# Will this change to a Trainium2 kernel pass its check?

The kernel runs 4 model parts in a row (eva02, gmlpl, whispd, pythia410) on the 8 cores of one Trainium2 chip. It is written with Tile and Bass and kept as a source tree under src/, which a build step joins into one file. The check builds it, runs it in the instruction-level simulator with the race detector on, and compares the outputs with a reference. The source before the change passes.

## The change

~~~diff
--- a/src/eva02/attention.py
+++ b/src/eva02/attention.py
@@ -6,8 +6,9 @@
 from src.eva02 import config as c
 HALF = c.TOKENS // 2
 class Pipeline:
-    def __init__(self, env, p, k, wave, warmers=0):
+    def __init__(self, env, p, k, wave, warmers=0, beside=None):
         self.env, self.nc, self.p, self.k, self.w = env, env.nc, p, k, p.w[wave]
+        self.beside = beside
         self.warmers = warmers
         self.units = [(slot, h) for slot in c.WAVES[wave] for h in range(c.HEADS)]
         self.n = len(self.units)
@@ -91,7 +92,7 @@
                 self.maximum(0)
                 self.exponential(0)
                 self.scores(1)
-                warm(self.env, self.s, self.k, 8)
+                self.beside(self.s) if self.beside else warm(self.env, self.s, self.k, 6)
             if r + 1 < self.n:
                 self.maximum(r + 1)
                 self.exponential(r + 1)
--- a/src/eva02/steps.py
+++ b/src/eva02/steps.py
@@ -7,7 +7,7 @@
 from src.eva02 import ffn, front, own
 def project(env, k, p):
     pairs, a = env.arena.pairs, env.arena
-    w, wb = p.w["a"], p.w["b"]
+    w = p.w["a"]
     with Section(env, "eva_front") as s:
         warm(env, s, k, 12)
         tabs = front.Tables(env, s, p, k)
@@ -18,31 +18,36 @@
         tabs.turn(ready)
         kr = front.Rotation(env, s, p, p.raw[:], p.kk[:], slice(0, c.TOKENS), a.pair(2, front.HALF), p.turnsin[0][:])
         qa = front.Rotation(env, s, p, w.raw[:], w.q[:], slice(0, 256), a.bank(3, 256), p.turnsin[1][:, :256])
-        qb = front.Rotation(env, s, p, wb.raw[:], wb.q[:], slice(256, 640), a.bank(1, 384), p.turnsin[0][:, :384])
         qa.swap(qraw, ready)
         kr.swap(raw, ready)
-        qbraw = front.queries(env, s, p, wb, 0, raw, None)
         kr.cosine(raw, tabs.done, on_pool=True)
         qa.cosine(qraw, tabs.done)
         qa.sine()
         kr.sine()
         qa.add()
         kr.add()
-        vdone = front.values(env, s, p, tabs.copied, ready)
-        qb.swap(qbraw)
-        qb.cosine(qbraw, tabs.done)
-        qb.sine(kr.done)
-        qb.add()
         s.keep(kr.done, p.raw, p.kk)
         s.keep(qa.done, w.raw, w.q)
-        s.keep(qb.done, wb.raw, wb.q)
-        s.keep(s.now("pe"), p.ht, p.wk, p.wq, p.wv, p.rot, k.ident)
-        s.keep(vdone, p.v, pairs[3], pairs[4])
-        s.keep([qb.read, qbraw], pairs[0])
+        s.keep(s.now("pe"), p.ht, p.wk, p.wq, p.rot, k.ident)
+        s.keep(raw, pairs[0])
         s.keep([qa.read, qraw], pairs[1])
         s.keep(kr.read, pairs[2])
-        s.keep(qb.done, *p.turnsin, p.cos, p.sin, p.cols.cols)
-        s.keep(vdone, p.cols.cols, p.bq8)
+        s.keep(tabs.copied, pairs[3])
+        s.keep(ready, pairs[3], pairs[4])
+        s.keep(s.now("dve"), *p.turnsin, p.cos, p.sin, p.cols.cols, p.rot, p.bq8)
+def late_projections(env, s, p, k, pipe):
+    a, wb = env.arena, p.w["b"]
+    vdone = front.values(env, s, p, None, None)
+    qbraw = front.queries(env, s, p, wb, 4, None, None)
+    qb = front.Rotation(env, s, p, wb.raw[:], wb.q[:], slice(256, 640), a.bank(5, 384), p.turnsin[0][:, :384])
+    qb.swap(qbraw)
+    qb.cosine(qbraw, None)
+    qb.sine()
+    qb.add()
+    pipe.mixed[-1], pipe.copied[-2], pipe.copied[-1], s.bank7 = vdone, qbraw, qb.read, vdone
+    s.keep(qb.done, wb.raw, wb.q, p.turnsin[0], p.cos, p.sin)
+    s.keep(s.now("pe"), p.ht, p.wq, p.wv, p.rot)
+    s.keep([vdone, qbraw], p.v, p.bq8)
 def columns(env, k, *sets):
     with Section(env, "columns") as s:
         free = None
--- a/src/schedule.py
+++ b/src/schedule.py
@@ -32,7 +32,8 @@
 TO_DRAM = "R (b a) d -> S b (R a) d"
 def program(env, k, stream, e, g, w, q):
     ea, eb, ga, gb = e.w["a"], e.w["b"], g.w["a"], g.w["b"]
-    pa, pb = Pipeline(env, e, k, "a", 2), Pipeline(env, e, k, "b", 2)
+    pb = Pipeline(env, e, k, "b", 2)
+    pa = Pipeline(env, e, k, "a", 2, lambda s: eva.late_projections(env, s, e, k, pa))
     e.cols2.clear(env)
     w.cols.clear(env)
     eload.first(env, e, stream)
@@ -40,13 +41,13 @@
     eload.second(env, e, stream)
     wload.source(env, w, stream)
     eva.project(env, k, e)
-    eva.columns(env, k, e.cols2, w.cols)
     Source(env, w, k, env.fill)
     eload.third(env, e, stream)
     gload.weights(env, g, stream)
     with meet(env, "a", ea.land[:]) as m:
         eva.attend(env, pa)
         m.scatter(ea.part[:], a=16)
+    eva.columns(env, k, e.cols2, w.cols)
     k.select(env)
     with meet(env, "a", ea.rows[:]) as m:
         eva.attend(env, pb, 3)
~~~

## Review

The diff moves the value and wave-b query projections out of eva.project into late_projections, which runs inside the attention Pipeline. From src/eva02/attention.py, named in the diff: how are mixed and copied waited on?

~~~text
$ cat -n src/eva02/attention.py | sed -n '1,80p'
1	from concourse.mybir import AluOpType as Alu
2	from concourse.mybir import ActivationFunctionType as Act
3	from src.common.env import AX
4	from src.common.section import wait
5	from src.common.warm import warm
6	from src.eva02 import config as c
7	HALF = c.TOKENS // 2
8	class Pipeline:
9	    def __init__(self, env, p, k, wave, warmers=0):
10	        self.env, self.nc, self.p, self.k, self.w = env, env.nc, p, k, p.w[wave]
11	        self.warmers = warmers
12	        self.units = [(slot, h) for slot in c.WAVES[wave] for h in range(c.HEADS)]
13	        self.n = len(self.units)
14	        self.round, self.turn, self.pair_of = 0, 0, []
15	    def use(self, s):
16	        self.s = s
17	        self.scored, self.top, self.expd, self.normed, self.turned, self.copied, self.valued = ({} for _ in range(7))
18	        self.mixed, self.freed = {}, [None, None]
19	        return self
20	    def take(self):
21	        pair, self.turn = self.turn % 2, self.turn + 1
22	        return pair, self.freed[pair]
23	    def give(self, pair, tick):
24	        self.freed[pair] = tick
25	    def scores(self, u):
26	        slot, h = self.units[u]
27	        nc, p, rows = self.nc, self.p, slice(64 * h, 64 * h + 64)
28	        pair, free = self.take()
29	        self.pair_of.append(pair)
30	        ps = self.env.arena.pair(pair, HALF)
31	        wait(nc.tensor, free)
32	        for i in range(2):
33	            mm = nc.tensor.matmul(ps[:, i, :], lhsT=self.w.q[rows, u // 2 * 128:(u // 2 + 1) * 128], rhs=p.kk[rows, i * HALF:(i + 1) * HALF], start=True, stop=True)
34	        t = self.scored[u] = self.s.pe(mm)
35	        self.s.keep(t, self.w.q, p.kk, self.env.arena.pairs[pair])
36	    def maximum(self, u):
37	        nc, p, pair = self.nc, self.p, self.pair_of[u]
38	        wait(nc.vector, self.scored.get(u), self.expd.get(u - 2))
39	        t = self.top[u] = self.s.dve(nc.vector.tensor_reduce(out=p.neg[u % 2][:], in_=self.env.arena.pair(pair, HALF), axis=AX.XY, op=Alu.max, negate=True))
40	        self.s.keep(t, p.neg[u % 2], self.env.arena.pairs[pair])
41	    def exponential(self, u):
42	        nc, p, pair, i = self.nc, self.p, self.pair_of[u], u % 2
43	        wait(nc.scalar, self.top.get(u), self.turned.get(u - 2))
44	        t = self.expd[u] = self.s.act(nc.scalar.activation(out=p.p[i][:].rearrange("p (i n) -> p i n", i=2), in_=self.env.arena.pair(pair, HALF), func=Act.Exp, bias=p.neg[i][:], accum_out=p.sum[i][:]))
45	        self.give(pair, t)
46	        self.s.keep(t, p.neg[i], p.p[i], p.sum[i], self.env.arena.pairs[pair])
47	    def normalize(self, u):
48	        nc, p, i = self.nc, self.p, u % 2
49	        wait(nc.vector, self.expd.get(u))
50	        wait(nc.vector, self.s.dve(nc.vector.reciprocal(p.sum[i][:], p.sum[i][:])))
51	        t = self.normed[u] = self.s.dve(nc.vector.tensor_scalar(out=p.p[i][:], in0=p.p[i][:], scalar1=p.sum[i][:], scalar2=None, op0=Alu.mult))
52	        self.s.keep(t, p.p[i], p.sum[i])
53	    def transpose(self, u):
54	        nc, p = self.nc, self.p
55	        pt = self.env.arena.bank16(4 + u % 2, c.TOKENS)
56	        wait(nc.tensor, self.normed.get(u), self.copied.get(u - 2))
57	        for j in range(c.SLOTS):
58	            mm = nc.tensor.transpose(pt[:, j * 128:(j + 1) * 128], p.p[u % 2][:, j * 128:(j + 1) * 128], self.k.ident[:])
59	        t = self.turned[u] = self.s.pe(mm)
60	        self.s.keep(t, p.p[u % 2], self.k.ident, self.env.arena.pairs[2])
61	    def copy(self, u):
62	        nc, p, i = self.nc, self.p, u % 2
63	        pt = self.env.arena.bank16(4 + i, c.TOKENS)
64	        if u % 3 == 0 or self.env.fill.left:
65	            wait(nc.vector, self.turned.get(u), self.valued.get(u - 2))
66	            t = self.s.dve(nc.vector.tensor_copy(p.pt[i][:], pt))
67	        else:
68	            wait(nc.scalar, self.turned.get(u), self.valued.get(u - 2))
69	            t = self.s.act(nc.scalar.copy(p.pt[i][:], pt))
70	        self.copied[u] = t
71	        self.s.keep(t, p.pt[i], self.env.arena.pairs[2])
72	    def values(self, u):
73	        slot, h = self.units[u]
74	        nc, p, rows, w = self.nc, self.p, slice(64 * h, 64 * h + 64), self.w
75	        mix = self.env.arena.bank(6, 128)
76	        wait(nc.tensor, self.copied.get(u), self.mixed.get(u // 2 - 1))
77	        for j in range(c.SLOTS):
78	            mm = nc.tensor.matmul(mix[rows, :], lhsT=p.v[:, j, rows], rhs=p.pt[u % 2][:, j * 128:(j + 1) * 128], start=j == 0, stop=j == c.SLOTS - 1)
79	        t = self.valued[u] = self.s.pe(mm)
80	        self.s.keep(t, p.v, p.pt[u % 2], self.env.arena.pairs[3])
~~~

The call sits after scores(1); take() alternates pairs 0 and 1, transposes use banks 4 and 5 and wait on copied.get(u-2), and values use bank 6 and wait on mixed.get(u//2-1). From late_projections in the diff to src/eva02/front.py: which banks, waits and engines do values, queries and Rotation use?

~~~text
$ cat -n src/eva02/front.py | sed -n '88,165p'
88	def keys_queries(env, s, p, w, ready):
89	    nc, a = env.nc, env.arena
90	    ps, pq = a.pair(0, HALF), a.bank(2, w.n * 128)
91	    t0 = w.slots[0] * 128
92	    for kt in range(c.KT):
93	        wait(nc.tensor, ready[:3], ready[kt])
94	        for h in range(2):
95	            mm = nc.tensor.matmul(ps[:, h, :], lhsT=p.wk[:, kt, :], rhs=p.ht[:, kt, h * HALF:(h + 1) * HALF], start=kt == 0, stop=kt == c.KT - 1)
96	        if kt == c.KT - 1:
97	            t = s.pe(mm)
98	        mm = nc.tensor.matmul(pq, lhsT=p.wq[:, kt, :], rhs=p.ht[:, kt, t0:t0 + w.n * 128], start=kt == 0, stop=kt == c.KT - 1)
99	    wait(nc.scalar, t)
100	    raw = s.act(nc.scalar.activation(out=p.raw[:].rearrange("p (h n) -> p h n", h=2), in_=ps, func=Act.Identity, bias=p.cols("b_k")))
101	    wait(nc.vector, s.pe(mm))
102	    qraw = s.dve(nc.vector.tensor_scalar(out=w.raw[:], in0=pq, scalar1=p.cols("b_q"), scalar2=0.125, op0=Alu.add, op1=Alu.mult))
103	    return raw, qraw
104	class Rotation:
105	    def __init__(self, env, s, p, src, dst, cols, ps, tmp):
106	        self.env, self.s, self.p, self.src, self.dst, self.cols, self.ps, self.tmp = env, s, p, src, dst, cols, ps, tmp
107	        self.two = len(ps.shape) == 3
108	    def view(self, t):
109	        return t.rearrange("p (h n) -> p h n", h=2) if self.two else t
110	    def swap(self, raw, free=None):
111	        nc = self.env.nc
112	        wait(nc.tensor, raw, free)
113	        if self.two:
114	            for h in range(2):
115	                mm = nc.tensor.matmul(self.ps[:, h, :], lhsT=self.p.rot[:], rhs=self.src[:, h * HALF:(h + 1) * HALF], start=True, stop=True)
116	        else:
117	            mm = nc.tensor.matmul(self.ps, lhsT=self.p.rot[:], rhs=self.src, start=True, stop=True)
118	        self.swapped = self.s.pe(mm)
119	    def cosine(self, raw, tables, on_pool=False):
120	        nc = self.env.nc
121	        engine, mark = (nc.gpsimd, self.s.pool) if on_pool else (nc.vector, self.s.dve)
122	        wait(engine, raw, tables)
123	        self.first = mark(engine.tensor_tensor(out=self.dst, in0=self.src, in1=self.p.cos[:, self.cols], op=Alu.mult))
124	    def sine(self, before=None):
125	        nc = self.env.nc
126	        wait(nc.vector, self.swapped, before)
127	        self.read = self.s.dve(nc.vector.tensor_tensor(out=self.view(self.tmp), in0=self.ps, in1=self.view(self.p.sin[:, self.cols]), op=Alu.mult))
128	    def add(self):
129	        wait(self.env.nc.vector, self.first, self.read)
130	        self.done = self.s.dve(self.env.nc.vector.tensor_tensor(out=self.dst, in0=self.dst, in1=self.tmp, op=Alu.add))
131	        return self.done
132	def queries(env, s, p, w, bank, free, ready):
133	    nc = env.nc
134	    t0, n = w.slots[0] * 128, w.n * 128
135	    ps = env.arena.bank(bank, n)
136	    wait(nc.tensor, free, ready)
137	    for kt in range(c.KT):
138	        mm = nc.tensor.matmul(ps, lhsT=p.wq[:, kt, :], rhs=p.ht[:, kt, t0:t0 + n], start=kt == 0, stop=kt == c.KT - 1)
139	    wait(nc.scalar, s.pe(mm))
140	    return s.act(nc.scalar.activation(out=w.raw[:], in_=ps, func=Act.Identity, scale=0.125, bias=p.bq8[:]))
141	def values(env, s, p, free, ready):
142	    nc, a = env.nc, env.arena
143	    wait(nc.tensor, free, ready)
144	    for i in range(c.SLOTS):
145	        ps = a.bank(6 + i // 4, 512)[:, (i % 4) * 128:(i % 4 + 1) * 128]
146	        for kt in range(c.KT):
147	            mm = nc.tensor.matmul(ps, lhsT=p.ht[:, kt, i * 128:(i + 1) * 128], rhs=p.wv[:, kt, :], start=kt == 0, stop=kt == c.KT - 1)
148	        if i == 3:
149	            t = s.pe(mm)
150	    wait(nc.scalar, t)
151	    a1 = s.act(nc.scalar.copy(p.v[:, 0:4, :].rearrange("p i e -> p (i e)"), a.bank(6)))
152	    wait(nc.scalar, s.pe(mm))
153	    return s.act(nc.scalar.copy(p.v[:, 4, :], a.bank(7, 128)))
~~~

queries uses the given bank and copies on scalar; Rotation runs a matmul with p.rot on the tensor engine, multiplies by p.cos on vector or gpsimd and by p.sin on vector; values fills banks 6 and 7 from p.ht and p.wv and copies on scalar. The earlier lines did not show the loop, so from the diff's hunk: what runs before and after the call?

~~~text
$ cat -n src/eva02/attention.py | sed -n '80,135p'
80	        self.s.keep(t, p.v, p.pt[u % 2], self.env.arena.pairs[3])
81	        if h == 1:
82	            i = u // 2
83	            wait(nc.scalar, t)
84	            t = self.mixed[i] = self.s.act(nc.scalar.activation(out=w.mixt[:, i * 128:(i + 1) * 128], in_=mix, func=Act.Identity, bias=p.cols("b_v")))
85	            self.s.keep(t, w.mixt, p.cols.cols, self.env.arena.pairs[3])
86	    def run(self, rounds):
87	        for _ in range(rounds):
88	            r, self.round = self.round, self.round + 1
89	            if r == 0:
90	                self.scores(0)
91	                self.maximum(0)
92	                self.exponential(0)
93	                self.scores(1)
94	                warm(self.env, self.s, self.k, 8)
95	            if r + 1 < self.n:
96	                self.maximum(r + 1)
97	                self.exponential(r + 1)
98	            if r + 2 < self.n:
99	                self.scores(r + 2)
100	            self.env.fill.put(self.s) or warm(self.env, self.s, self.k, self.warmers)
101	            if r < self.n:
102	                self.normalize(r)
103	                self.transpose(r)
104	            if 0 <= r - 1 < self.n:
105	                self.copy(r - 1)
106	                self.values(r - 1)
107	    def out(self, i):
108	        nc, p, w, s = self.nc, self.p, self.w, self.s
109	        pair, free = self.take()
110	        ps = self.env.arena.pair(pair)
111	        wait(nc.tensor, self.mixed.get(i), free)
112	        for h in range(2):
113	            mm = nc.tensor.matmul(ps[:, h, :], lhsT=w.mixt[:, i * 128:(i + 1) * 128], rhs=p.wo[:, h * 512:(h + 1) * 512], start=True, stop=True)
114	        t = s.pe(mm)
115	        wait(nc.vector, t)
116	        a = s.dve(nc.vector.tensor_copy(w.part[:, i, 0:512], ps[:, 0, :]))
117	        wait(nc.scalar, t)
118	        b = s.act(nc.scalar.copy(w.part[:, i, 512:1024], ps[:, 1, :]))
119	        self.give(pair, [a, b])
120	        s.keep(t, w.mixt, p.wo)
121	        s.keep([a, b], w.part, self.env.arena.pairs[pair])
122	    def finish(self):
123	        self.run(self.n + 1 - self.round)
124	        for i in range(self.w.n):
125	            self.out(i)
~~~

Because late_projections in the diff now uses p.ht, p.wq, p.wv, p.cos, p.sin, p.rot, bq8, turnsin and raw later than before: where does src/ declare these tiles?

~~~text
$ grep -rnE 'turnsin|bq8|\bwv\b|\bht\b|\brot\b|\braw\b|\bwq\b' src/eva02/plan.py
11:        self.ht = t("e_ht", [128, c.KT, c.TOKENS])
12:        self.wk, self.wq, self.wv = (t(f"e_w{n}", [128, c.KT, c.COLS]) for n in "kqv")
17:        self.raw = t("e_rawk", [128, c.TOKENS])
19:        self.turnsin = [t("e_turnsin0", [128, c.TOKENS])]
33:        self.rot = t("e_rot", [128, 128])
34:        self.turnsin.append(t("e_turnsin1", [128, 384]))
35:        self.bq8 = t("e_bq8", [128, 1], F32)
51:        self.ht = t(f"e_ht2_{w}", [128, c.KT, n * 128])
53:        self.raw = t(f"e_raw_{w}", [128, n * 128])
~~~

Lines 89 to 106 put the new call after scores(1) and before fill.put, normalize(0) and transpose(0); finish and out use take() pairs. The grep points to src/eva02/plan.py lines 11 to 35 and 51 to 53 for the late tiles. Where do these tiles lie, and who else is placed in the same memory?

~~~text
$ cat -n src/eva02/plan.py | sed -n '1,75p'
1	from src.common.arena import F32
2	from src.common.columns import Columns
3	from src.common.norm import NormBuffers, STATS
4	from src.eva02 import config as c
5	class Plan:
6	    def __init__(self, env, k):
7	        a, s = env.arena, env.src
8	        t = a["front"].take
9	        self.x = [t(f"e_x{i}", [128, c.D]) for i in range(c.SLOTS)]
10	        self.xn = [t(f"e_xn{i}", [128, c.D]) for i in range(c.SLOTS)]
11	        self.ht = t("e_ht", [128, c.KT, c.TOKENS])
12	        self.wk, self.wq, self.wv = (t(f"e_w{n}", [128, c.KT, c.COLS]) for n in "kqv")
13	        self.cs = t("e_cs", [128, 2, c.SLOTS, 32])
14	        self.csx = t("e_csx", [128, 2, c.SLOTS, 128])
15	        self.ga16 = t("e_ga16", [128, 2, c.KT])
16	        self.ga = t("e_ga", [128, 2, c.KT], F32)
17	        self.raw = t("e_rawk", [128, c.TOKENS])
18	        self.ln1 = [NormBuffers(a["front"], f"e_ln1_{i}", 128, c.D, k.power) for i in range(c.SLOTS)]
19	        self.turnsin = [t("e_turnsin0", [128, c.TOKENS])]
20	        a["front"].rewind()
21	        self.wgu = t("e_wgu", [128, c.KT, 2, c.FF])
22	        self.wdown = t("e_wdown", [c.FFW, c.FFK, c.D])
23	        t = a["main"].take
24	        self.brow = [None, t("e_brow1", [1, c.D])]
25	        self.bgu = t("e_bgu", [1, 2, c.FF])
26	        self.silu = [t(f"e_silu{i}", [128, c.FF]) for i in range(2)]
27	        vec = [(n, s("eva02_" + n), 128) for n in ("g_m", "b_m")] + [(n, s("eva02_" + n), c.FFW) for n in ("g_hid", "b_hid")]
28	        self.cols2 = Columns(env, a["main"], "e2", 6, vec)
29	        env.main_free = a["main"].at
30	        self.brow[0] = t("e_brow0", [1, c.D])
31	        self.cos = t("e_cos", [128, c.TOKENS])
32	        self.sin = t("e_sin", [128, c.TOKENS])
33	        self.rot = t("e_rot", [128, 128])
34	        self.turnsin.append(t("e_turnsin1", [128, 384]))
35	        self.bq8 = t("e_bq8", [128, 1], F32)
36	        self.kk = t("e_kk", [128, c.TOKENS])
37	        self.v = t("e_v", [128, c.SLOTS, c.COLS])
38	        self.neg = [t(f"e_neg{i}", [128, 1], F32) for i in range(2)]
39	        self.sum = [t(f"e_sum{i}", [128, 1], F32) for i in range(2)]
40	        self.p = [t(f"e_p{i}", [128, c.TOKENS]) for i in range(2)]
41	        self.pt = [t(f"e_pt{i}", [128, c.TOKENS]) for i in range(2)]
42	        self.wo = t("e_wo", [128, c.D])
43	        self.w = {w: Wave(env, a["wave_" + w], k, w) for w in c.WAVES}
44	        self.cols = Columns(env, a["main"], "e", 6, [(n, s("eva02_" + n), 128) for n in ("b_q", "b_k", "b_v")])
45	class Wave:
46	    def __init__(self, env, zone, k, w):
47	        t, n, own = zone.take, len(c.WAVES[w]), c.own_rows(w)
48	        self.name, self.slots, self.own, self.n = w, c.WAVES[w], own, n
49	        self.land = t(f"e_land_{w}", [128, n, c.D])
50	        self.rows = t(f"e_rows_{w}", [128, n, c.D])
51	        self.ht = t(f"e_ht2_{w}", [128, c.KT, n * 128])
52	        self.part = t(f"e_part_{w}", [128, n, c.D])
53	        self.raw = t(f"e_raw_{w}", [128, n * 128])
54	        self.q = t(f"e_q_{w}", [128, n * 128])
55	        self.mixt = t(f"e_mixt_{w}", [128, n * 128])
56	        self.xo = t(f"e_xo_{w}", [own, c.D])
57	        self.x1 = t(f"e_x1_{w}", [own, c.D], F32)
58	        self.xn = t(f"e_xn2_{w}", [own, c.D])
59	        self.ln = NormBuffers(zone, f"e_ln2_{w}", own, c.D, k.power)
60	        self.hid = t(f"e_hid_{w}", [128, n, c.FF])
61	        self.hst = t(f"e_hst_{w}", [128, n, STATS], F32)
62	        self.st_rows = t(f"e_str_{w}", [n * STATS, 128], F32)
63	        self.st_all = t(f"e_sta_{w}", [n * STATS, 8, 128], F32)
64	        self.mv = t(f"e_mv_{w}", [128, n, 2], F32)
65	        self.hidt = t(f"e_hidt_{w}", [c.FFW, c.FFK, n * 128])
66	        self.out = env.arena["link"].take(f"e_out_{w}", [own, c.D])
~~~

plan.py lines 20 to 22 rewind the front zone, from which ht, wq and wv were taken too, and place wgu and wdown from its start, and line 29 records main_free just before brow0, cos, sin, rot and bq8. From those names: who places tiles over these bytes?

~~~text
$ grep -rnE 'main_free|rewind|wgu|wdown|a\["front"\]|def third|def weights|fill\.left|bank7|pairs =|singles' src
src/gmlpl/plan.py:9:        t = a["front"].take
src/gmlpl/plan.py:10:        env.gmlp_weights = a["front"].at
src/gmlpl/plan.py:27:            a["wave_" + w].rewind()
src/gmlpl/steps.py:9:    pairs = env.arena.pairs
src/gmlpl/steps.py:19:    w, pairs = p.w[wave], env.arena.pairs
src/gmlpl/steps.py:42:    w, pairs = p.w[wave], env.arena.pairs
src/gmlpl/pieces.py:23:        wait(nc.vector, t, s.bank7)
src/gmlpl/load.py:3:def weights(env, p, stream, after=None):
src/schedule.py:94:    eva.pieces(env, len(env.fill.left))
src/schedule.py:112:        eva.pieces(env, len(env.fill.left))
src/schedule.py:147:        eva.pieces(env, len(env.fill.left))
src/common/warm.py:7:    wait(env.nc.tensor, s.bank7)
src/common/warm.py:23:            wait(self.env.nc.tensor, s.bank7)
src/common/warm.py:25:            s.bank7 = [s.bank7, t]
src/common/section.py:29:        self.lines, self.kept, self.bank7 = env.lines, {}, None
src/common/arena.py:20:    def rewind(self, to=None):
src/common/arena.py:32:        self.pairs = [nc.alloc_psum_tensor(f"banks{i}", [128, 1 + (i < 3), 512], F32) for i in range(5)]
src/whispd/plan.py:14:        self.wdown = t("w_wdown", [128, c.FK, c.D])
src/whispd/plan.py:24:        a["side"].rewind(at)
src/whispd/plan.py:31:        a["side"].rewind(at)
src/whispd/plan.py:44:        zone.rewind(env.main_free)
src/whispd/plan.py:48:        zone.rewind(at)
src/whispd/plan.py:50:        zone.rewind(at)
src/whispd/plan.py:57:        zone.rewind(at)
src/whispd/plan.py:76:        zone.rewind(start)
src/whispd/plan.py:78:        zone.rewind(start)
src/whispd/plan.py:80:        zone.rewind(start)
src/whispd/plan.py:83:        zone.rewind(start)
src/whispd/ffn.py:26:            mm = nc.tensor.matmul(ps[:, h, :], lhsT=p.hid[:, m, :], rhs=p.wdown[:, m, h * 384:(h + 1) * 384], start=m == 0, stop=m == c.FK - 1)
src/whispd/ffn.py:32:    s.keep(ticks[-1], p.hid, p.wdown)
src/whispd/load.py:18:    stream.load([(p.wup, p.wup[:], by_k(env, "up"))], [(p.wdown, p.wdown[:], by_k(env, "down"))], after=after)
src/pythia410/output.py:25:            nc.tensor.matmul(ps[:, h, :], lhsT=p.hid[:, m, :], rhs=p.wdown[:, m, h * 512:(h + 1) * 512], start=m == 0, stop=False)
src/pythia410/output.py:35:    s.keep(ticks[1], p.hid, p.wdown, p.mixt, p.wo)
src/pythia410/plan.py:9:        zone.rewind()
src/pythia410/plan.py:13:        zone.rewind(env.block_diagonal)
src/pythia410/plan.py:15:        a["front"].rewind()
src/pythia410/plan.py:16:        self.vc = a["front"].take("p_vc", [128, c.B, c.COLS])
src/pythia410/plan.py:17:        self.brow = [a["front"].take(f"p_brow{i}", [1, c.D]) for i in range(2)]
src/pythia410/plan.py:18:        assert a["front"].at <= env.gmlp_weights
src/pythia410/plan.py:20:        zone.rewind()
(65 lines in all)
~~~

The grep showed gmlpl/plan.py line 9 taking front memory after the rewound eva tiles, arena.py line 32 making five PSUM tensors (0 to 2 of two banks, 3 and 4 of one), and section.py line 29 starting bank7 as None. From section.py: what does keep turn into?

~~~text
$ cat -n src/common/section.py | sed -n '1,75p'
1	from collections import namedtuple
2	Tick = namedtuple("Tick", "line n")
3	class Line:
4	    def __init__(self, tc, name, step=1):
5	        self.sem, self.step, self.n = tc.alloc_semaphore(name), step, 0
6	    def mark(self, inst):
7	        inst.then_inc(self.sem, self.step)
8	        self.n += self.step
9	        return Tick(self, self.n)
10	    @property
11	    def now(self):
12	        return Tick(self, self.n)
13	def flat(ticks):
14	    for t in ticks:
15	        if isinstance(t, (list, tuple)) and not isinstance(t, Tick):
16	            yield from flat(t)
17	        elif t is not None:
18	            yield t
19	def wait(engine, *ticks):
20	    top = {}
21	    for t in flat(ticks):
22	        if t.n > top.get(t.line, 0):
23	            top[t.line] = t.n
24	    for line, n in top.items():
25	        engine.wait_ge(line.sem, n)
26	class Section:
27	    def __init__(self, env, name):
28	        self.env, self.name, self.done = env, name, {}
29	        self.lines, self.kept, self.bank7 = env.lines, {}, None
30	    def __enter__(self):
31	        for line in self.lines.values():
32	            line.n = 0
33	        self.guard = self.env.tc.tile_critical(name=self.name, done=self.done)
34	        self.guard.__enter__()
35	        return self
36	    def __exit__(self, *error):
37	        if error[0] is None:
38	            for (_, line), (tensor, n) in self.kept.items():
39	                self.done.setdefault((line.sem, n), []).append(tensor[:])
40	            for line in self.lines.values():
41	                if line.n:
42	                    self.done.setdefault((line.sem, line.n), [])
43	        return self.guard.__exit__(*error)
44	    def pe(self, inst):
45	        return self.lines["pe"].mark(inst)
46	    def act(self, inst):
47	        return self.lines["act"].mark(inst)
48	    def dve(self, inst):
49	        return self.lines["dve"].mark(inst)
50	    def pool(self, inst):
51	        return self.lines["pool"].mark(inst)
52	    def now(self, name):
53	        return self.lines[name].now
54	    def keep(self, ticks, *tensors):
55	        for tick in flat([ticks]):
56	            for tensor in tensors:
57	                key = tensor.name, tick.line
58	                if tick.n > self.kept.get(key, (None, 0))[1]:
59	                    self.kept[key] = tensor, tick.n
~~~

section.py lines 36 to 43 pass the kept ticks per tensor into tile_critical's done, and the last value of each used line with an empty list. Whether the rewound wgu, wdown and the gmlpl tiles after them reach the bytes of e_ht, wq and wv needs sizes. From plan.py's names: which tiles does gmlpl/plan.py take at line 9 onward?

~~~text
$ grep -rnE '^(D|KT|SLOTS|FF|FFW|FFK|TOKENS|COLS|HEADS|WAVES|[A-Z]+(, [A-Z]+)+) = |^ +self\.[a-z0-9_, ]+ = .*\bt\(f?"g_|gmlp_weights|\.load\(|tile_critical' src
src/gmlpl/config.py:2:D = 768
src/gmlpl/config.py:3:KT = D // 128
src/gmlpl/config.py:8:TOKENS = 128 * TILES
src/gmlpl/config.py:10:WAVES = {"a": (0, 1), "b": (2, 3)}
src/gmlpl/plan.py:10:        env.gmlp_weights = a["front"].at
src/gmlpl/plan.py:11:        self.win = t("g_win", [128, c.KT, 2, c.CH])
src/gmlpl/plan.py:12:        self.wout = t("g_wout", [128, c.CK, c.D])
src/gmlpl/plan.py:13:        self.wpos = t("g_wpos", [128, c.TILES, c.TOKENS])
src/gmlpl/plan.py:14:        self.wt = t("g_wt", [128, c.TILES, c.TOKENS])
src/gmlpl/plan.py:15:        self.gs = t("g_gs", [128, c.CH])
src/gmlpl/plan.py:16:        self.bs = t("g_bs", [128, c.CH])
src/gmlpl/plan.py:17:        self.v = [t(f"g_v{i}", [128, c.CH]) for i in range(c.TILES)]
src/gmlpl/plan.py:19:        self.bv = t("g_bv", [1, c.CH])
src/gmlpl/plan.py:20:        self.bpos = t("g_bpos", [1, c.TOKENS])
src/gmlpl/plan.py:21:        self.bout = t("g_bout", [1, c.D])
src/gmlpl/plan.py:35:        self.part = t(f"g_part_{w}", [128, n, c.D])
src/gmlpl/plan.py:36:        self.xn = t(f"g_xn_{w}", [c.OWN, c.D])
src/gmlpl/plan.py:37:        self.out = t(f"g_out_{w}", [c.OWN, c.D])
src/gmlpl/plan.py:39:        self.rows = t(f"g_rows_{w}", [128, n, c.D])
src/gmlpl/plan.py:40:        self.ht = t(f"g_ht_{w}", [128, c.KT, n * 128])
src/gmlpl/plan.py:41:        self.land = t(f"g_land_{w}", [128, n, c.D])
src/gmlpl/plan.py:42:        self.u = t(f"g_u_{w}", [128, c.CK, n * 128])
src/gmlpl/plan.py:43:        self.vst = t(f"g_vst_{w}", [128, n, STATS], F32)
src/gmlpl/plan.py:44:        self.st_rows = t(f"g_str_{w}", [n * STATS, 128], F32)
src/gmlpl/plan.py:45:        self.st_all = t(f"g_sta_{w}", [n * STATS, 8, 128], F32)
src/gmlpl/plan.py:46:        self.mv = t(f"g_mv_{w}", [128, n, 2], F32)
src/gmlpl/load.py:7:    stream.load([(p.wpos, p.wpos[:], s("gmlpl_w_pos0").rearrange("(i p) n -> p i n", p=128))], win, after=after)
src/gmlpl/load.py:15:    stream.load(rows, p.cols.loads(), [(p.wout, p.wout[:], s("gmlpl_w_out0").rearrange("(j p) n -> p j n", p=128))])
src/common/section.py:33:        self.guard = self.env.tc.tile_critical(name=self.name, done=self.done)
src/common/stream.py:11:        with self.env.tc.tile_critical(name="load", done=done):
src/whispd/config.py:3:D = 768
src/whispd/config.py:4:KT = D // 128
src/whispd/config.py:8:HEADS = 3
src/whispd/config.py:10:COLS = HEADS * HD
src/whispd/config.py:14:FF = 384
src/whispd/load.py:7:    stream.load(
src/whispd/load.py:13:    stream.load(
src/whispd/load.py:18:    stream.load([(p.wup, p.wup[:], by_k(env, "up"))], [(p.wdown, p.wdown[:], by_k(env, "down"))], after=after)
src/whispd/load.py:21:    stream.load([(tile, tile[:], by_k(env, name))], after=after)
src/pythia410/config.py:2:D = 1024
(64 lines in all)
~~~

gmlpl/plan.py lines 9 to 14 put g_win, g_wout, g_wpos and g_wt behind the rewound wgu and wdown; gmlpl/load.py lines 7 and 15 load g_wpos and g_wout; the eva sizes were cut off. stream.py line 11 wraps loads in a tile_critical. From there: when does a load issue, and on which queue?

~~~text
$ cat -n src/common/stream.py | sed -n '1,45p'
1	RING = 12
2	class Stream:
3	    def __init__(self, env, ring=RING):
4	        self.env = env
5	        self.sems = [env.tc.alloc_semaphore(f"load_{i}") for i in range(ring)]
6	        self.next = 0
7	        self.queues = {"sp": env.nc.sync, "act": env.nc.scalar}
8	    def load(self, *groups, queue="sp", after=None):
9	        issue = self.queues[queue]
10	        done = {}
11	        with self.env.tc.tile_critical(name="load", done=done):
12	            if after is not None:
13	                issue.keepalive_nop([issue.lower_ap(after[:])])
14	            for group in groups:
15	                sem = self.sems[self.next % len(self.sems)]
16	                self.next += 1
17	                count = 0
18	                for _, out, src in group:
19	                    issue.dma_start(out=out, in_=src).then_inc(sem, 16)
20	                    count += 16
21	                done[(sem, count)] = list({id(t): t[:] for t, _, _ in group}.values())
22	                if after is not None:
23	                    done[(sem, count)].append(after[:])
24	                    after = None
~~~

stream.py lines 11 to 21 emit each load where program order stands, on the SP queue by default, and list its tiles in tile_critical's done. So a gmlpl load emitted before eva.attend matters if its bytes reach e_ht, e_wq or e_wv. From plan.py and gmlpl/plan.py: which sizes do the config names give, and which tiles do eload.third and gload.weights load?

~~~text
$ grep -rnE '^(CH|CK|FF|FFW|FFK|D|KT|TOKENS|COLS|SLOTS|TILES|HD)\b.* = |^D, |^(D|F|E|H|T)[A-Z]*, |\bp\.(wgu|wdown|win|wout|wt)(, p\.|\[:\]\b)|def (third|weights|take|zone)' src
src/gmlpl/config.py:2:D = 768
src/gmlpl/config.py:3:KT = D // 128
src/gmlpl/config.py:4:CH = 384
src/gmlpl/config.py:5:CK = CH // 128
src/gmlpl/config.py:7:TILES = 4
src/gmlpl/config.py:8:TOKENS = 128 * TILES
src/gmlpl/pieces.py:25:        s.keep(t, *p.v[:last + 1], p.wt, p.bpos, self.k.ones)
src/gmlpl/load.py:3:def weights(env, p, stream, after=None):
src/gmlpl/load.py:6:    win = [(p.win, p.win[:, :, i, :], by_k(s("gmlpl_w_in0")[:, bass.ds(me * c.CH + i * c.INNER, c.CH)])) for i in (1, 0)]
src/gmlpl/load.py:15:    stream.load(rows, p.cols.loads(), [(p.wout, p.wout[:], s("gmlpl_w_out0").rearrange("(j p) n -> p j n", p=128))])
src/gmlpl/spatial.py:51:    s.keep(t, *p.v[:last + 1], p.wt, p.bpos, k.ones)
src/common/arena.py:10:    def take(self, name, shape, dtype=BF16):
src/whispd/config.py:3:D = 768
src/whispd/config.py:4:KT = D // 128
src/whispd/config.py:9:HD = 64
src/whispd/config.py:10:COLS = HEADS * HD
src/whispd/config.py:14:FF = 384
src/whispd/load.py:18:    stream.load([(p.wup, p.wup[:], by_k(env, "up"))], [(p.wdown, p.wdown[:], by_k(env, "down"))], after=after)
src/pythia410/config.py:2:D = 1024
src/pythia410/config.py:3:KT = D // 128
src/pythia410/config.py:6:HD = 64
src/pythia410/config.py:7:COLS = 128
src/pythia410/config.py:10:FF = 512
src/pythia410/output.py:35:    s.keep(ticks[1], p.hid, p.wdown, p.mixt, p.wo)
src/pythia410/attention.py:26:def weights(env, s, p, k, banks, ready, free=None):
src/pythia410/load.py:18:    stream.load([(p.wup, p.wup[:], by_k(env, "up"))], [(p.wdown, p.wdown[:], by_k(env, "down"))], after=after)
src/eva02/config.py:2:SLOTS = len(ORDER)
src/eva02/config.py:3:TOKENS = 128 * SLOTS
src/eva02/config.py:4:D = 1024
src/eva02/config.py:5:KT = D // 128
src/eva02/config.py:7:HD = 64
src/eva02/config.py:8:COLS = HEADS * HD
src/eva02/config.py:9:FF = 336
src/eva02/config.py:10:FFK, FFW = 3, 112
src/eva02/attention.py:20:    def take(self):
src/eva02/ffn.py:22:    s.keep(t, w.ht, p.wgu, p.bgu, k.ones)
src/eva02/load.py:21:def third(env, p, stream, after=None):
src/eva02/load.py:23:    gu = [(p.wgu, p.wgu[:, :, i, :], by_k(s("eva02_w_" + n))) for i, n in enumerate(("gate", "up"))]
src/eva02/load.py:25:    stream.load([(p.wdown, p.wdown[:], s("eva02_w_down").rearrange("(j p) n -> p j n", p=c.FFW))])
~~~

The sizes make wgu 10752 and wdown 6144 bytes per partition at two bytes each, so g_win starts at 16896, before x and xn of 20480 end if SLOTS is 5. The grep pointed to arena.py line 10 for take. From there: are tiles packed without gaps, and does take give plain allocations at fixed offsets or tracked slots?

~~~text
$ cat -n src/common/arena.py | sed -n '1,50p'
1	from concourse import mybir
2	BF16, F32, U8 = mybir.dt.bfloat16, mybir.dt.float32, mybir.dt.uint8
3	WIDTH = {BF16: 2, F32: 4, U8: 1}
4	BASE = 16512
5	TOP = 229312
6	HOME = (0, 0, 1, 1, 2, 2, 3, 4)
7	class Zone:
8	    def __init__(self, nc, name, start, end):
9	        self.nc, self.name, self.start, self.end, self.at, self.high = nc, name, start, end, start, start
10	    def take(self, name, shape, dtype=BF16):
11	        size = WIDTH[dtype]
12	        for n in shape[1:]:
13	            size *= n
14	        size = (size + 31) // 32 * 32
15	        assert self.at + size <= self.end, f"zone {self.name}: {name} needs {size} bytes, {self.end - self.at} left"
16	        tensor = self.nc.alloc_sbuf_tensor_at(name, list(shape), dtype, offset=self.at)
17	        self.at += size
18	        self.high = max(self.high, self.at)
19	        return tensor
20	    def rewind(self, to=None):
21	        self.at = self.start if to is None else to
22	class Arena:
23	    def __init__(self, nc, zones):
24	        self.nc = nc
25	        assert nc.sbuf_base <= BASE
26	        self.slab = nc.alloc_sbuf_tensor("arena", [128, TOP - nc.sbuf_base], U8)
27	        at, self.zones = BASE, {}
28	        for name, size in zones:
29	            self.zones[name] = Zone(nc, name, at, at + size)
30	            at += size
31	        assert at <= TOP, f"zones reach {at - TOP} bytes past the end"
32	        self.pairs = [nc.alloc_psum_tensor(f"banks{i}", [128, 1 + (i < 3), 512], F32) for i in range(5)]
33	    def __getitem__(self, name):
34	        return self.zones[name]
35	    def homes(self, banks):
36	        return [self.pairs[i] for i in sorted({HOME[b] for b in banks})]
37	    def bank(self, i, n=512, rows=128):
38	        return self.pairs[HOME[i]][:rows, i % 2 if i < 6 else 0, :n]
39	    def bank16(self, i, n=1024, rows=128):
40	        return self.pairs[HOME[i]][:].bitcast(BF16)[:rows, i % 2 if i < 6 else 0, :n]
41	    def pair(self, i, n=512, rows=128):
42	        return self.pairs[i][:rows, :, :n]
~~~

arena.py lines 10 to 19 pack tiles at fixed offsets rounded to 32, with alloc_sbuf_tensor_at and no slots, so g_win at 16896 to 26112 meets e_ht from 20480 with SLOTS 5, as v[:, 4] in front.py suggests. The stale read's outcome needs the library: where does it name overlapping or alias tensors?

~~~text
$ grep -rnE '(stale|another tensor|uninitiali[sz]ed|unwritten|no longer own|overwritten by|overlapping (tensor|alloc|write)|alias).*|def alloc_sbuf_tensor_at' lib/concourse
(library or docs, not printed)
~~~

The grep in lib/concourse showed alias pair and hazard counters in tile_rust.pyi lines 1074 and 1076. warm.py, fill, columns and the pairs[4] release stayed unread. Does the check report the reads of e_ht and e_wq as stale?

## Verdict

1. The change moves the value and wave-b query matmuls from eva.project into eva.attend, after eload.third and gload.weights in program order. They read e_ht, e_wq and e_wv.
2. Before, project finished those reads before the loads were emitted.
3. plan.py lines 9 to 14 and 20 to 22, with arena.py lines 12 to 17: x and xn take 2*5*1024*2 = 20480 bytes, so e_ht spans 20480 to 30720, wk ends at 32768, wq at 34816, wv at 36864. After the rewind, wgu takes 8*2*336*2 = 10752 and wdown 3*1024*2 = 6144, so g_win likely starts at 16896 (no other front taker between is assumed). It ends at 26112, g_wout at 30720, g_wpos at 34816. gmlpl/load.py lines 6, 7 and 15 load these.
4. stream.py lines 11 to 21 emit the loads at once, so Tile likely orders them after project and before attend. The late matmuls then read weights in place of e_ht and e_wq. This weighs most and likely fires.
5. Closed inside the section: bank 4 waits for qbraw, bank 5 for qb.read, bank 6 and v for vdone (attention.py lines 56 and 76); no wait cycle was seen in those lines.
6. Open: later use of bank 7, whose pairs[4] late_projections does not keep, main_free tenants over cos and sin, and the moved columns. Wrong values is the nearest alternative.

Forecast: bad read.

## The check

~~~text
tile_stack_eva02_gmlpl_whispd_pythia410.py: 50 modules, 2455 lines
E   concourse.bass_interp.WorkerFailure: Worker process crashed during simulation: 1 (exit code 1), 2 (exit code 1), 3 (exit code 1), 4 (exit code 1), 5 (exit code 1), 6 (exit code 1), 7 (exit code 1), 8 (exit code 1)
E   Worker 1 raised RuntimeError: Attempt to read data for sbuf tensor timed_kernel/e_ht_126 (id: 28) accessed memory that's potentially conflicting with
E     - timed_kernel/g_win_211 (debug: Some(OpDebugInfo(OpDebugInfoData { op_name: None, tensorizer_id: None, filename: Some("tile_stack_eva02_gmlpl_whispd_pythia410.py"), lineno: Some(102), bass_funcname: Some("common_arena__Zone.take"), kernel_name: Some("test_tile_stack_eva02_gmlpl_whispd_pythia410:timed_kernel"), 
E    [len(self.mem_ids) = 256]
E   caused by RuntimeError: in instruction I-753: OpDebugInfo(OpDebugInfoData { op_name: None, tensorizer_id: None, filename: Some("tile_stack_eva02_gmlpl_whispd_pythia410.py"), lineno: Some(1207), bass_funcname: Some("eva02_front__values"), kernel_name: Some("test_tile_stack_eva02_gmlpl_whispd_pythia410:timed_kernel"), 
E   (The other workers' errors are in this exception's `raised`, and on stderr.)
1 failed
~~~

## Finding the cause

The output shows front.values reading e_ht where g_win was last written, which confirms the overlap; the bank 7 release, the main_free tenants and the moved columns stay open. From the change's hunk in src/schedule.py: where after the first attend can gload.weights stand, and what follows on the stream and in the phases after it?

~~~text
$ cat -n src/schedule.py | sed -n '30,90p'
30	ZONES = (("const", 1792), ("front", 43520), ("main", 22528), ("wave_a", 33920), ("wave_b", 44288), ("side", 58496), ("link", 8192))
31	ORDERED = {mybir.EngineType.PE, mybir.EngineType.Activation, mybir.EngineType.DVE, mybir.EngineType.Pool}
32	TO_DRAM = "R (b a) d -> S b (R a) d"
33	def program(env, k, stream, e, g, w, q):
34	    ea, eb, ga, gb = e.w["a"], e.w["b"], g.w["a"], g.w["b"]
35	    pb = Pipeline(env, e, k, "b", 2)
36	    pa = Pipeline(env, e, k, "a", 2, lambda s: eva.late_projections(env, s, e, k, pa))
37	    e.cols2.clear(env)
38	    w.cols.clear(env)
39	    eload.first(env, e, stream)
40	    wload.mask(env, w)
41	    eload.second(env, e, stream)
42	    wload.source(env, w, stream)
43	    eva.project(env, k, e)
44	    Source(env, w, k, env.fill)
45	    eload.third(env, e, stream)
46	    gload.weights(env, g, stream)
47	    with meet(env, "a", ea.land[:]) as m:
48	        eva.attend(env, pa)
49	        m.scatter(ea.part[:], a=16)
50	    eva.columns(env, k, e.cols2, w.cols)
51	    k.select(env)
52	    with meet(env, "a", ea.rows[:]) as m:
53	        eva.attend(env, pb, 3)
54	        eva.own_rows(env, k, e, "a", pb)
55	        m.gather(ea.xn[:], SPREAD, a=16)
56	    wload.attention_weights(env, w, stream, after=ea.x1)
57	    with meet(env, "b", eb.land[:]) as m:
58	        eva.attend(env, pb)
59	        m.scatter(eb.part[:], a=16)
60	    with meet(env, "a", ea.st_all[:]) as m:
61	        eva.gate(env, k, e, "a")
62	        m.gather(ea.st_rows[:], STATS)
63	    wload.ffn_weights(env, w, stream, after=ea.ht)
64	    with meet(env, "b", eb.rows[:]) as m:
65	        eva.own_rows(env, k, e, "b", 2)
66	        m.gather(eb.xn[:], SPREAD, a=16)
67	    with meet(env, "a", ea.land[:]) as m:
68	        eva.down(env, k, e, "a")
69	        m.scatter(ea.part[:], a=16)
70	    eva.gate(env, k, e, "b", [0])
71	    with meet(env, "a", ga.rows[:], env.y0[0:2]) as m:
72	        eva.finish(env, k, e, "a", 2)
73	        gmlp.norm_rows(env, g, "a", ea.out)
74	        m.gather(ga.xn[:], SPREAD, a=16)
75	        m.gather(ea.out[:], TO_DRAM, a=16)
76	    eva.gate(env, k, e, "b", [1])
77	    gmlp.ahead(env, k, g)
78	    with meet(env, "a", ga.st_all[:]) as m:
79	        gmlp.project_in(env, k, g, "a", main=False)
80	        m.gather(ga.st_rows[:], STATS)
81	    wenter.residual_rows(env, w)
82	    eva.store(env, ea)
83	    gmlp.project_main(env, k, g, "a")
84	    with meet(env, "b", eb.st_all[:]) as m:
85	        eva.gate(env, k, e, "b", [2])
86	        m.gather(eb.st_rows[:], STATS)
87	    with meet(env, "a", w.land[:, 0, :], ga.land[:]) as m:
88	        gmlp.mix(env, k, g, "a")
89	        m.scatter(g.part3[:], whisp.TO_OWNERS, a=wc.OWN)
90	        gmlp.partials(env, k, g, "a")
~~~

The schedule keeps gload.weights at line 46, before the attend of line 48; its next neighbours on a stream are the wload calls at lines 56 and 63, and gmlp work shows from line 73. From line 46: which queue do the loads of gmlpl/load.py use, and do they depend on anything else emitted between?

~~~text
$ cat -n src/gmlpl/load.py | sed -n '1,20p'
1	from concourse import bass
2	from src.gmlpl import config as c
3	def weights(env, p, stream, after=None):
4	    s, me = env.src, env.rank_on(env.nc.sync)
5	    by_k = lambda ap: ap.rearrange("(k p) n -> p k n", p=128)
6	    win = [(p.win, p.win[:, :, i, :], by_k(s("gmlpl_w_in0")[:, bass.ds(me * c.CH + i * c.INNER, c.CH)])) for i in (1, 0)]
7	    stream.load([(p.wpos, p.wpos[:], s("gmlpl_w_pos0").rearrange("(i p) n -> p i n", p=128))], win, after=after)
8	    rows = [
9	        (p.bv, p.bv[:], env.ins["gmlpl_b_in0"][bass.ds(me * c.CH + c.INNER, c.CH)].unsqueeze(0)),
10	        (p.bpos, p.bpos[:], s("gmlpl_b_pos0").rearrange("a b -> b a")),
11	        (p.bout, p.bout[:], s("gmlpl_b_out0").unsqueeze(0)),
12	        (p.gs, p.gs[:], s("gmlpl_g_s0").partition_broadcast(128)),
13	        (p.bs, p.bs[:], s("gmlpl_b_s0").partition_broadcast(128)),
14	    ]
15	    stream.load(rows, p.cols.loads(), [(p.wout, p.wout[:], s("gmlpl_w_out0").rearrange("(j p) n -> p j n", p=128))])
~~~

The eva.attend of schedule.py line 48 also decides the place. From line 45: what does eva02/load.py load in third, and does any of it lie past byte 16896 of the front zone?

~~~text
$ cat -n src/eva02/load.py | sed -n '1,32p'
1	from concourse import bass
2	from src.eva02 import config as c
3	def by_k(ap):
4	    return ap.rearrange("(k p) n -> p k n", p=128)
5	def first(env, p, stream):
6	    s, x = env.src, env.src("eva02_x")
7	    w = {n: [(t, t[:], s("eva02_w_" + n).rearrange("(p k) n -> p k n", p=128))] for t, n in ((p.wk, "k"), (p.wq, "q"), (p.wv, "v"))}
8	    tables = [(p.cs, p.cs[:, i], s("eva02_" + n).rearrange("(s p) e -> p s e", p=128)) for i, n in enumerate(("cos", "sin"))]
9	    stream.load(*[[(p.x[i], p.x[i][:], x[tile * 128:(tile + 1) * 128, :])] for i, tile in enumerate(c.ORDER)], w["v"])
10	    gains = [(p.ga16, p.ga16[:, i], s("eva02_" + n).rearrange("(p k) -> p k", p=128)) for i, n in enumerate(("g_a", "b_a"))]
11	    stream.load(gains, w["k"], w["q"], p.cols.loads(), tables, queue="act")
12	def second(env, p, stream):
13	    s, me = env.src, env.rank_on(env.nc.sync)
14	    stream.load([(p.wo, p.wo[:], s("eva02_w_o"))], p.cols2.loads())
15	    rows = []
16	    for w in p.w.values():
17	        for i, slot in enumerate(w.slots):
18	            rows.append((w.xo, w.xo[16 * i:16 * i + 16, :], s("eva02_x")[bass.ds(me * 16 + c.ORDER[slot] * 128, 16), :]))
19	    rows += [(p.brow[i], p.brow[i][:], s("eva02_b_" + n).unsqueeze(0)) for i, n in enumerate(("o", "down"))]
20	    stream.load(rows)
21	def third(env, p, stream, after=None):
22	    s = env.src
23	    gu = [(p.wgu, p.wgu[:, :, i, :], by_k(s("eva02_w_" + n))) for i, n in enumerate(("gate", "up"))]
24	    stream.load(gu, [(p.bgu, p.bgu[:, i, :], s("eva02_b_" + n).unsqueeze(0)) for i, n in enumerate(("gate", "up"))])
25	    stream.load([(p.wdown, p.wdown[:], s("eva02_w_down").rearrange("(j p) n -> p j n", p=c.FFW))])
~~~

gmlpl/load.py uses the SP queue for wpos, win, rows and wout and takes nothing emitted in between; third loads wgu and wdown, which end at 16896 of the front zone by the sizes, and bgu, which lies in the main zone. The moved columns stay open. From Source and env.fill in schedule.py line 44 and the columns of line 50: do the filled pieces read w.cols?

~~~text
$ grep -rnE 'class Source|class Fill|fill\.|\bp\.cols|w\.cols|cols\.turn|pairs\[[34]\]|homes\(|a\.bank\(7|bank\(7|free = |cols2' src
src/gmlpl/project.py:32:        used.append(s.act(nc.scalar.activation(out=w.u[:, m, :], in_=ps, func=Act.Gelu_apprx_tanh, bias=p.cols("b_u", m))))
src/gmlpl/project.py:34:    s.keep(used[-1], w.u, p.cols.cols)
src/gmlpl/steps.py:11:        t = p.cols.turn(env, k.ident, s)
src/gmlpl/steps.py:12:        s.keep(t, pairs[3], p.cols.cols)
src/gmlpl/steps.py:22:        ready = turn_slots(env, s, k, w.rows, w.ht, (4, 5, 6), p.cols, "g_a", "b_a", (1, 3, 5))
src/gmlpl/steps.py:23:        s.keep(ready, p.cols.cols)
src/gmlpl/steps.py:24:        s.keep(ready[-3:], pairs[2], pairs[3])
src/gmlpl/steps.py:29:        s.keep(t, pairs[3])
src/gmlpl/steps.py:39:        s.keep(done, env.arena.pairs[3])
src/gmlpl/steps.py:46:        s.keep(ps_done, pairs[3])
src/gmlpl/steps.py:50:        s.keep(mixed, pairs[2], pairs[3], w.u)
src/gmlpl/pieces.py:10:            fill.add(lambda s, m=m: self.mix(s, m))
src/gmlpl/pieces.py:13:                fill.add(lambda s, i=i, h=h: self.partial(s, i, h))
src/gmlpl/load.py:15:    stream.load(rows, p.cols.loads(), [(p.wout, p.wout[:], s("gmlpl_w_out0").rearrange("(j p) n -> p j n", p=128))])
src/schedule.py:37:    e.cols2.clear(env)
src/schedule.py:38:    w.cols.clear(env)
src/schedule.py:50:    eva.columns(env, k, e.cols2, w.cols)
src/schedule.py:95:    eva.pieces(env, len(env.fill.left))
src/schedule.py:113:        eva.pieces(env, len(env.fill.left))
src/schedule.py:148:        eva.pieces(env, len(env.fill.left))
src/common/warm.py:11:    s.keep(t, k.ident, *env.arena.homes([BANK]))
src/common/warm.py:15:class Fill:
src/common/warm.py:26:            s.keep(t, *self.env.arena.homes([BANK]))
src/common/arena.py:35:    def homes(self, banks):
src/whispd/self_attention.py:71:    s.keep(u, *env.arena.homes([bank]))
src/whispd/source.py:5:class Source:
src/whispd/source.py:9:            fill.add(lambda s, kt=kt: self.turn(s, kt))
src/whispd/source.py:12:                fill.add(lambda s, g=g, h=h: self.keys(s, g, h))
src/whispd/source.py:14:            fill.add(lambda s, i=i: self.values(s, i))
src/whispd/source.py:33:        u = s.act(nc.scalar.activation(out=p.ckt[g][:, cols], in_=ps, func=Act.Identity, bias=p.cols(f"b_ck{g}")))
src/whispd/source.py:35:        s.keep(u, p.ckt[g], p.cols.cols)
src/whispd/steps.py:35:        env.fill.put(s, 2) or warm(env, s, k, 6)
src/whispd/steps.py:41:        env.fill.put(s, 1)
src/whispd/block.py:20:                u = s.act(nc.scalar.activation(out=dst[:, kt, :], in_=ps[:, i, :], func=Act.Identity, scale=p.cols(gain, kt), bias=p.cols(bias, kt)))
src/whispd/block.py:22:                u = s.dve(nc.vector.tensor_scalar(out=dst[:, kt, :], in0=ps[:, i, :], scalar1=p.cols(gain, kt), scalar2=p.cols(bias, kt), op0=Alu.mult, op1=Alu.add))
src/whispd/block.py:24:        s.keep(u, *env.arena.homes([bank]), p.cols.cols)
src/whispd/block.py:46:        t = s.dve(nc.vector.tensor_scalar(out=dst[g][:, :src.shape[-1]], in0=src, scalar1=p.cols(f"{name}{g}"), scalar2=scale, op0=Alu.add, op1=Alu.mult))
src/whispd/block.py:47:        s.keep(t, *env.arena.homes([banks[g]]))
src/whispd/ffn.py:14:        out.append(s.act(nc.scalar.activation(out=p.hid[:, m, :], in_=ps, func=Act.Gelu_apprx_tanh, bias=p.cols("b_up", m))))
src/whispd/ffn.py:16:    s.keep(out[-1], p.cols.cols)
(99 lines in all)
~~~

Because late_projections sets bank7 and keeps no pairs[4], warm in src/common/warm.py, found earlier at lines 7 to 25, decides who touches bank 7 in the same section: what does it write, wait for and keep?

~~~text
$ cat -n src/common/warm.py | sed -n '1,50p'
1	from src.common.section import wait
2	BANK = 7
3	def warm(env, s, k, n):
4	    if not n:
5	        return None
6	    from_ident = k.ident[:].unsqueeze(1).to_broadcast([128, 4, 128])
7	    wait(env.nc.tensor, s.bank7)
8	    for _ in range(n):
9	        mm = env.nc.tensor.matmul(env.arena.bank(BANK), lhsT=k.ident[:], rhs=from_ident, start=True, stop=True)
10	    t = s.pe(mm)
11	    s.keep(t, k.ident, *env.arena.homes([BANK]))
12	    return t
13	def prime(env, s, k, func):
14	    s.keep(s.act(env.nc.scalar.activation(out=k.prime[:], in_=k.ones[:, :1], func=func)), k.prime, k.ones)
15	class Fill:
16	    def __init__(self, env):
17	        self.env, self.left = env, []
18	    def add(self, work):
19	        self.left.append(work)
20	    def put(self, s, n=1):
21	        found = bool(self.left)
22	        for _ in range(min(n, len(self.left))):
23	            wait(self.env.nc.tensor, s.bank7)
24	            t = self.left.pop(0)(s)
25	            s.bank7 = [s.bank7, t]
26	            s.keep(t, *self.env.arena.homes([BANK]))
27	        return found
~~~

warm.py lines 23 to 26 make each fill piece wait for s.bank7 and keep bank 7, so vdone is covered where a piece runs; source.py line 33 reads w.cols in a keys piece, which columns fills. From source.py lines 9 to 14: how many pieces precede keys?

~~~text
$ cat -n src/whispd/source.py | sed -n '1,50p'
1	from concourse.mybir import ActivationFunctionType as Act
2	from src.common.section import wait
3	from src.common.warm import BANK
4	from src.whispd import config as c
5	class Source:
6	    def __init__(self, env, p, k, fill):
7	        self.env, self.nc, self.p, self.k = env, env.nc, p, k
8	        for kt in range(c.KT):
9	            fill.add(lambda s, kt=kt: self.turn(s, kt))
10	        for g in range(len(c.GROUPS)):
11	            for h in range(2):
12	                fill.add(lambda s, g=g, h=h: self.keys(s, g, h))
13	        for i in range(c.ST):
14	            fill.add(lambda s, i=i: self.values(s, i))
15	    def turn(self, s, kt):
16	        nc, p = self.nc, self.p
17	        ps = self.env.arena.bank16(BANK, c.SRC)
18	        for i in range(c.ST):
19	            tr = nc.tensor.transpose(ps[:, i * 128:(i + 1) * 128], p.mem[:, i, kt * 128:(kt + 1) * 128], self.k.ident[:])
20	        t = s.pe(tr)
21	        wait(nc.scalar, t)
22	        u = s.act(nc.scalar.copy(p.memt[:, kt, :], ps))
23	        s.keep(t, p.mem, self.k.ident)
24	        s.keep(u, p.memt)
25	        return u
26	    def keys(self, s, g, h):
27	        nc, p, (x, m) = self.nc, self.p, c.GROUPS[g]
28	        ps, cols = self.env.arena.bank(BANK, 384, m), slice(h * 384, (h + 1) * 384)
29	        for kt in range(c.KT):
30	            mm = nc.tensor.matmul(ps, lhsT=p.wckv[:, kt, 0, x:x + m], rhs=p.memt[:, kt, cols], start=kt == 0, stop=kt == c.KT - 1)
31	        t = s.pe(mm)
32	        wait(nc.scalar, t)
33	        u = s.act(nc.scalar.activation(out=p.ckt[g][:, cols], in_=ps, func=Act.Identity, bias=p.cols(f"b_ck{g}")))
34	        s.keep(t, p.wckv, p.memt)
35	        s.keep(u, p.ckt[g], p.cols.cols)
36	        return u
37	    def values(self, s, i):
38	        nc, p = self.nc, self.p
39	        ps = self.env.arena.bank(BANK, c.COLS)
40	        nc.tensor.matmul(ps, lhsT=self.k.ones[:], rhs=p.bv[:, 1, :], start=True, stop=False)
41	        for kt in range(c.KT):
42	            mm = nc.tensor.matmul(ps, lhsT=p.memt[:, kt, i * 128:(i + 1) * 128], rhs=p.wckv[:, kt, 1, :], start=False, stop=kt == c.KT - 1)
43	        t = s.pe(mm)
44	        wait(nc.scalar, t)
45	        u = s.act(nc.scalar.copy(p.cv[:, i, :], ps))
46	        s.keep(t, p.memt, p.wckv, self.k.ones, p.bv)
47	        s.keep(u, p.cv)
48	        return u
~~~

The earlier grep pointed to whispd/plan.py line 44, where a zone rewinds to main_free, in front of the eva cos, sin, rot and bq8. From that line: which whispd tiles lie there?

~~~text
$ cat -n src/whispd/plan.py | sed -n '5,60p'
5	class Plan:
6	    def __init__(self, env, k):
7	        a, s = env.arena, env.src
8	        t = a["side"].take
9	        self.wckv = t("w_wckv", [128, c.KT, 2, c.COLS])
10	        self.wqkv = t("w_wqkv", [128, c.KT, 3, c.COLS])
11	        env.whisp_kept = a["side"].at
12	        self.wcq = t("w_wcq", [128, c.KT, c.COLS])
13	        self.wup = t("w_wup", [128, c.KT, c.FF])
14	        self.wdown = t("w_wdown", [128, c.FK, c.D])
15	        self.ckt = [t(f"w_ckt{g}", [n, c.SRC]) for g, (_, n) in enumerate(c.GROUPS)]
16	        self.cv = t("w_cv", [128, c.ST, c.COLS])
17	        self.bv = t("w_bv", [1, 2, c.COLS])
18	        self.brow = [t(f"w_brow{i}", [1, c.D]) for i in range(3)]
19	        self.mask = t("w_mask", [c.T, c.T])
20	        self.pay = t("w_pay", [c.T, c.PAY], F32)
21	        at = a["side"].at
22	        self.pd = t("w_pd", [c.T, c.D])
23	        self.y2own = t("w_y2own", [c.OWN, c.D])
24	        a["side"].rewind(at)
25	        self.hi = t("w_hi", [c.T, c.D])
26	        self.lo = t("w_lo", [c.T, c.D])
27	        at = env.whisp_outputs = a["side"].at
28	        self.mem = t("w_mem", [128, c.ST, c.D])
29	        self.memt = t("w_memt", [128, c.KT, c.SRC])
30	        end = a["side"].at
31	        a["side"].rewind(at)
32	        self.wo = t("w_wo", [128, c.KT, c.D])
33	        self.wco = t("w_wco", [128, c.KT, c.D])
34	        assert a["side"].at == end
35	        self.hid = t("w_hid", [128, c.FK, c.T])
36	        self.land = t("w_land", [c.T, 1, c.D])
37	        vec = [(n, s("whispd_" + n), 128) for n in ("g_a", "b_a", "g_c", "b_c", "g_m", "b_m", "b_up")]
38	        for n in ("b_q", "b_k", "b_cq", "b_ck"):
39	            vec += [(f"{n}{g}", env.ins["whispd_" + n][x:x + m], m) for g, (x, m) in enumerate(c.GROUPS)]
40	        self.cols = Columns(env, a["side"], "w", 6, vec)
41	        self.tokens(env, k)
42	    def tokens(self, env, k):
43	        zone = env.arena["main"]
44	        zone.rewind(env.main_free)
45	        t = zone.take
46	        at = zone.at
47	        self.mix = t("w_mix", [c.HALF, c.COLS])
48	        zone.rewind(at)
49	        self.pays = t("w_pays", [c.OWN, 8, c.PAY], F32)
50	        zone.rewind(at)
51	        self.x0 = t("w_x0", [c.OWN, c.D])
52	        self.y1 = t("w_y1", [c.OWN, c.D])
53	        self.xn2 = t("w_xn2", [c.OWN, c.D])
54	        at = zone.at
55	        self.y = t("w_y", [c.T, c.D])
56	        env.whisp_y = at, zone.at
57	        zone.rewind(at)
58	        self.xb = t("w_xb", [c.T, c.D])
59	        self.xn = t("w_xn", [c.T, c.D])
60	        self.ln = [NormBuffers(zone, f"w_ln{i}", n, c.D, k.power) for i, n in enumerate((c.T, c.T, c.OWN))]
~~~

source.py lines 8 to 12 queue one turn piece per kt before keys, with KT 768/128 = 6, against the two-slot wave's 2*2+1 = 5 rounds, so columns behind that attend likely serves keys in time; plan.py lines 44 to 60 name main_free tenants, but not their loads. Does emitting gload.weights behind the first attend remove the stale read?

The message names e_ht read by front.values while its bytes were last written through g_win. The change calls late_projections from eva.attend at schedule.py line 48, but gload.weights still stands ahead at line 46. By eva02/plan.py lines 9 to 22 and arena.py lines 12 to 17, wgu and wdown end at 10752 + 6144 = 16896, so g_win covers 16896 to 26112, while e_ht covers 20480 to 30720. The load of g_win was emitted after project, whose kept reads no longer cover the values and wave-b queries. g_wout also covers e_ht up to 30720, and g_wpos, 30720 to 34816, covers e_wk and e_wq. The loads must be emitted after the late matmuls.

~~~diff
--- a/src/schedule.py
+++ b/src/schedule.py
@@ -43,10 +43,10 @@
     eva.project(env, k, e)
     Source(env, w, k, env.fill)
     eload.third(env, e, stream)
-    gload.weights(env, g, stream)
     with meet(env, "a", ea.land[:]) as m:
         eva.attend(env, pa)
         m.scatter(ea.part[:], a=16)
+    gload.weights(env, g, stream)
     eva.columns(env, k, e.cols2, w.cols)
     k.select(env)
     with meet(env, "a", ea.rows[:]) as m:
~~~

The check likely passes: the loads of g_win, g_wout and g_wpos come after the late reads of e_ht, e_wq and e_wv, and nothing read needs them earlier. The remaining risk is a main_free tenant or a queue order around the first meet.

~~~text
tile_stack_eva02_gmlpl_whispd_pythia410.py: 50 modules, 2455 lines
Relative error of output 0 in the simulator: 5.331e-03
Relative error of output 1 in the simulator: 6.437e-03
Relative error of output 2 in the simulator: 7.844e-03
Relative error of output 3 in the simulator: 8.276e-03
1 passed
~~~

The fix was run again with one part left out at a time (lines of the changed kernel):
- src/schedule.py:46: needed; without it: E   concourse.bass_interp.WorkerFailure: Worker process crashed during simulation: 1 (exit code 1), 2 (exit code 1), 3 (exit code 1), 4 (exit code 1), 5 (exit code 1), 6 (exit code 1), 7 (exit code 1)
- src/schedule.py:50: needed; without it: E   concourse.bass_interp.WorkerFailure: Worker process crashed during simulation: 3 (exit code 1), 5 (exit code 1), 8 (exit code 1)

## Why

In the changed src/schedule.py, gload.weights is emitted before eva.attend, which now runs late_projections and with it front.values. The eva02 and gmlpl plans both take tiles from the front zone: after the rewind in src/eva02/plan.py, wgu and wdown fill 10752 + 6144 = 16896 bytes, and g_win follows up to 26112. With five slots, e_ht starts at 20480, so g_win covers part of it. The run stopped in front.values, at a read of e_ht reported as potentially conflicting with g_win. With gload.weights moved behind the first attend, the check passed. The runs do not isolate g_wout over e_ht or g_wpos over e_wq.

In these runs, emitting gload.weights before the value projection's read of e_ht failed; emitting it after that read, whether the read stood in project or in the first attend, held.

Read before the verdict: src/eva02/attention.py:1-80, src/eva02/front.py:88-165, src/eva02/attention.py:80-135, src/eva02/plan.py:1-75, src/common/section.py:1-75, src/common/stream.py:1-45, src/common/arena.py:1-50.
